# Will this change to a Trainium2 kernel pass its check?

The kernel runs 3 model parts in a row (pythia410, gru, glmedge) on the 8 cores of one Trainium2 chip. It is written with Tile and Bass and kept as a source tree under src/, which a build step joins into one file. The check builds it, runs it in the instruction-level simulator with the race detector on, and compares the outputs with a reference. The source before the change passes.

## The change

~~~diff
--- a/src/common/weave.py
+++ b/src/common/weave.py
@@ -2,12 +2,12 @@
     for s in stages:
         for _ in s:
             pass
-def phase(mains, timed=()):
+def phase(mains, timed=(), pace=1.0):
     clock, rows = 0.0, [[chain, whole, 0.0] for chain, whole in mains]
     due = sorted(((t, n, chain) for n, (chain, times) in enumerate(timed) for t in times), key=lambda x: x[:2])
     while rows or due:
         if due and (not rows or due[0][0] <= clock):
-            clock += next(due.pop(0)[2], 0.0)
+            clock += next(due.pop(0)[2], 0.0) * pace
             continue
         row = min(rows, key=lambda r: r[2] / r[1])
         cost = next(row[0], None)
@@ -15,5 +15,5 @@
             rows.remove(row)
         else:
             row[2] += cost
-            clock += cost
+            clock += cost * pace
 
--- a/src/glmedge/plan.py
+++ b/src/glmedge/plan.py
@@ -3,15 +3,19 @@
 from src.glmedge.config import B, G, KT
 BG = B * G
 def early():
-    return [("wkv", (P, KT, 256), BF16), ("kT", (P, B, 2, P), BF16), ("vc", (P, B, 2, P), BF16), ("kc", (P, 2, 4, 2, P), BF16), ("csb", (P, 2), BF16),
+    return [("wkv", (P, KT, 256), BF16), ("kT", (P, B, 2, P), BF16), ("vc", (P, B, 2, P), BF16), ("kc", (P, 2, 4, 2, P), BF16, (0, 3)), ("csb", (P, 2), BF16),
             ("csf", (P, 2), F32), ("swap", (P, 64, 2), BF16), ("rt", (P, P), BF16), ("sel", (BG, B), BF16), ("one", (P, 1), F32), ("ident32", (P, P), F32),
             ("yg", (P, CORES, 48), BF16), ("y", (P, CORES, B), BF16), ("sqy", (P, CORES, B), BF16), ("h", (P, KT, B), BF16),
             ("rs", (P, 3, B), F32), ("qkv", (P, 6, B), BF16), ("qT", (P, B, G), BF16), ("kn", (P, B), BF16), ("vn", (B, P), BF16),
-            ("pr", (P, B, G), F32), ("sT", (P, 2, BG), F32), ("mx", (BG, 2), F32), ("p", (BG, 257), F32), ("den", (BG, 2), F32),
-            ("pb", (BG, 257), BF16), ("pn", (BG, B), BF16), ("pT", (P, 2, BG), BF16), ("pnT", (B, BG), BF16),
-            ("mixb", (P, G, B), BF16), ("mixg", (P, CORES, BG), BF16), ("y2T", (P, 2, 48), BF16), ("y2b", (48, 256), BF16)]
+            ("pr", (P, B, G), F32), ("mx", (BG, 2), F32), ("den", (BG, 2), F32),
+            ("pn", (BG, B), BF16), ("pT", (P, 2, BG), BF16), ("pnT", (B, BG), BF16),
+            ("mixb", (P, G, B), BF16), ("y2T", (P, 2, 48), BF16)]
 def place(arena, at):
     t, end = arena.table("e", early(), at)
+    u, _ = arena.table("e", [("sT", (P, 2, BG), F32), ("p", (BG, 257), F32), ("pb", (BG, 257), BF16), ("mixg", (P, CORES, BG), BF16)],
+                          arena.at("e_kc"), (4, 9))
+    t |= u
+    t["y2b"] = arena.place("e_y2b", (48, 256), BF16, arena.at("p_xs"), (5, 9))
     t["wq"] = arena.place("e_wq", (P, KT, 512), BF16, arena.at("p_land"), (4, 9))
     t["wo"] = arena.place("e_wo", (P, KT, 256), BF16, arena.at("p_wup"), (5, 9))
     m = SimpleNamespace(**t)
--- a/src/gru/mlp.py
+++ b/src/gru/mlp.py
@@ -13,16 +13,18 @@
     a = dve.mark(dve.eng.scalar_tensor_tensor(m.x1b[:, 0:n], bank.f32(n), v.f32("g_b_o"), x, op0=ALU.add, op1=ALU.add))
     b = dve.mark(dve.eng.scalar_tensor_tensor(x1, bank.f32(n), v.f32("g_b_o"), x, op0=ALU.add, op1=ALU.add))
     bank.free = (b,)
-    m.xa_in, m.x1b_sent = X.x1.gather(m.xa[:, :, 0:n], m.x1b[:, 0:n], "R p t -> S p R t", a)
+    m.turn += 1
+    m.xa_in, m.x1b_sent = X.x1.gather(m.xa[:, m.turn % 2, :, 0:n], m.x1b[:, 0:n], "R p t -> S p R t", a)
     yield 8 * (0.004 + n * 0.00047)
 def norm(L, m, k, ring, s0, s1):
     pe, act, dve, n = L.pe, L.act, L.dve, (s1 - s0) * B
     bank = ring.take(pe)
     pe.wait(m.xa_in, k.ready)
-    a = pe.mark(chain(pe, bank.f32(n), [(k.avg[:], m.xa[:, i, 0:n]) for i in range(KT)]))
+    xa = m.xa[:, m.turn % 2, :, 0:n]
+    a = pe.mark(chain(pe, bank.f32(n), [(k.avg[:], xa[:, i, :]) for i in range(KT)]))
     c, sq = m.cc[:, :, 0:n], m.sq[:, :, 0:n]
     dve.wait(a)
-    a = dve.mark(dve.eng.tensor_tensor(c, m.xa[:, :, 0:n], bank.f32(n).unsqueeze(1).to_broadcast([P, KT, n]), op=ALU.subtract))
+    a = dve.mark(dve.eng.tensor_tensor(c, xa, bank.f32(n).unsqueeze(1).to_broadcast([P, KT, n]), op=ALU.subtract))
     bank.free = (a,)
     act.wait(a)
     b = act.mark(act.eng.square(sq, c))
@@ -49,13 +51,15 @@
         ins = act.eng.activation(m.hid[:, u, 0:n], out[:, u, :], ACT.Relu, bias=m.bup[:, u:u + 1])
     a = act.mark(ins)
     bank.free = (a,)
-    m.hg_in, m.hid_sent = X.hid.gather(m.hg[:, :, :, 0:n], m.hid[:, :, 0:n], "R p u t -> S p R u t", a)
+    m.hg_turn = 1 - m.hg_turn
+    m.hg_in, m.hid_sent = X.hid.gather(m.hg[:, m.hg_turn, :, :, 0:n], m.hid[:, :, 0:n], "R p u t -> S p R u t", a)
     yield 16 * (0.004 + n * 0.00047)
 def narrow(L, m, v, k, ring, X, S, y1d, yg, s0, s1):
     pe, act, dve, n = L.pe, L.act, L.dve, (s1 - s0) * B
     bank = ring.take(pe)
     pe.wait(m.hg_in, m.wdn_in)
-    a = pe.mark(chain(pe, bank.f32(n), [(m.wdn[:, i, :], m.hg[:, i // 2, i % 2, 0:n]) for i in range(2 * KT)]))
+    hg = m.hg[:, m.hg_turn]
+    a = pe.mark(chain(pe, bank.f32(n), [(m.wdn[:, i, :], hg[:, i // 2, i % 2, 0:n]) for i in range(2 * KT)]))
     dve.wait(a, m.yg_sent, *getattr(m, "y1b_read", ()))
     y = dve.mark(dve.eng.scalar_tensor_tensor(m.y1b[:, 0:n], bank.f32(n), v.f32("g_b_mdown"), m.x1[:, s0 * B:s1 * B], op0=ALU.add, op1=ALU.add))
     bank.free = (y,)
--- a/src/gru/plan.py
+++ b/src/gru/plan.py
@@ -6,14 +6,14 @@
     return [("win", (P, KT, 3, P), BF16), ("wbk", (P, KT, 3, P), BF16), ("wo", (P, KT, P), BF16), ("wup", (P, KT, 2 * P), BF16),
             ("wdn", (P, 2 * KT, P), BF16), ("bcol", (P, 3, B), BF16), ("h0", (B, 9, P), BF16), ("hT", (P, STEPS + 1, KT, B), BF16),
             ("th", (P, 2 * B), F32), ("mine", (P, 2, B), BF16), *gates, ("bup", (P, 2), F32),
-            ("x1", (P, STEPS * B), F32), ("x1b", (P, P), BF16), ("xa", (P, KT, P), BF16), ("cc", (P, KT, P), BF16),
-            ("sq", (P, KT, P), BF16), ("rs", (P, 3, P), F32), ("hid", (P, 2, P), BF16), ("hg", (P, CORES, 2, P), BF16),
+            ("x1", (P, STEPS * B), F32), ("x1b", (P, P), BF16), ("xa", (P, 2, KT, P), BF16), ("cc", (P, KT, P), BF16),
+            ("sq", (P, KT, P), BF16), ("rs", (P, 3, P), F32), ("hid", (P, 2, P), BF16), ("hg", (P, 2, CORES, 2, P), BF16),
             ("y1b", (P, P), BF16), ("rows", (P, P), BF16)]
 def place(arena, at):
     t, end = arena.table("g", table(), at)
     m = SimpleNamespace(**t)
     m.bank_free, m.sent, m.state_in, m.th_free, m.h_in = [None] * 2, [None] * 2, None, None, {}
     m.x1b_sent = m.hid_sent = m.yg_sent = None
-    m.rows_sent = ()
+    m.rows_sent, m.turn, m.hg_turn = (), 0, 0
     return m, end
 
--- a/src/pythia410/plan.py
+++ b/src/pythia410/plan.py
@@ -8,7 +8,7 @@
             ("vecb", (P, 38), BF16), ("vec", (P, 38), F32), ("cs", (P, 2, 8, NT), BF16), ("st", (P, 2, 2, 6), F32), ("mv", (P, 2, 2), F32), ("rs", (P, 2), F32), 
             ("fr", (P, 2, 4, 16), F32), ("m4", (P, 2, 4, 4, 8), F32), ("qb", (P, 2, 4, 64), BF16),
             ("wdn", (P, 4, D), BF16), ("wo", (P, D), BF16), ("qk", (66, 4, T), BF16), ("va", (P, NT, 2, 65), BF16),
-            ("mx", (P, 2, 2, 4), F32), ("nm", (P, 2, 2), BF16), ("xs", (P, CHUNKS, KT, 32), BF16), ("pT", (P, 4, NT, P), BF16, (1, 5)), ("rc", (P, 2, 2), F32),
+            ("mx", (P, 2, 2, 4), F32), ("nm", (P, 2, 2), BF16), ("xs", (P, CHUNKS, KT, 32), BF16, (0, 4)), ("pT", (P, 4, NT, P), BF16, (1, 5)), ("rc", (P, 2, 2), F32),
             ("mix", (P, 2, 2, 64), BF16), ("mixT", (P, 2, CH), BF16), ("hid", (P, 2, 4, CH), BF16),
             ("part", (P, CORES, CH), BF16, (1, 5)), ("recv", (P, CORES, CH), BF16),
             ("xc", (P, NT, P), BF16), ("y0T", (P, CH), BF16), ("odd", (P, 4, P), BF16), ("rowsT", (P, 2, P), BF16),
--- a/src/schedule.py
+++ b/src/schedule.py
@@ -19,24 +19,26 @@
     L, S, Q, k, p, ring = w.L, w.S, w.Q, w.k, w.p, w.ring
     loads.tokens(p, S, w.pi, w.pid, 0)
     loads.qkv_weights(p, S, w.pi)
-    loads.tokens(p, S, w.pi, w.pid, 1)
     loads.vectors(p, Q, w.pi)
     loads.small(p, Q, w.pi)
-    loads.up_weights(p, S, w.pi)
     A, B, C, U = norm(L, p, k, ring, w.X, 0), norm(L, p, k, ring, w.X, 1), qkv(L, p, k, ring, 0), up(L, p, ring, 0)
     warm(L, k, ring)
     run(A)
-    for c in range(3):
-        send(p, w.X, c)
+    send(p, w.X, 0)
+    S.lane.wait(p.xs_in[0])
+    loads.tokens(p, S, w.pi, w.pid, 1)
+    loads.up_weights(p, S, w.pi)
     S.lane.wait(p.land_in[0])
     loads.down_weights(p, S, w.pi)
     prepare.qkv(L, p, k, ring)
     prepare.angles(L, p, k, ring)
-    next(B)
     prepare.up(L, p, ring)
     run(spread(L, p, 0))
+    for c in (1, 2):
+        send(p, w.X, c, p.land_in[0])
     for stage in (C, C, U, C, U, C, U):
         next(stage)
+    next(B)
     prepare.constants(L, p, k)
     run(spread(L, p, 1), U, B, attend.peaks(L, p, k, ring, 0), attend.peaks(L, p, k, ring, 1))
 def others(w):
@@ -81,10 +83,13 @@
         yield from steps.step(w.L, w.g, w.X, s)
 def gru_rows(w):
     L, g, ring = w.L, w.g, w.ring
-    for s0, s1 in GROUPS:
-        yield from g_mlp.project(L, g, w.v, ring, w.X, w.p.odd, s0, s1)
+    for n, (s0, s1) in enumerate(GROUPS):
+        if n != 3:
+            yield from g_mlp.project(L, g, w.v, ring, w.X, w.p.odd, s0, s1)
         yield from g_mlp.norm(L, g, w.k, ring, s0, s1)
         yield from g_mlp.widen(L, g, ring, w.X, s0, s1)
+        if n == 2:
+            yield from g_mlp.project(L, g, w.v, ring, w.X, w.p.odd, *GROUPS[3])
         yield from g_mlp.narrow(L, g, w.v, w.k, ring, w.X, w.S, w.y1d, w.e.yg[:], s0, s1)
 def glm_keys(w):
     for q in range(2):
@@ -113,19 +118,21 @@
     loads.columns(p, S, w.pi, w.pid)
     phase(both(0), [(others(w), (5, 8, 9, 10))])
     g_loads.mlp(g, S, w.gi)
-    phase(both(1), [(C, (5, 7)), (T, (6,)), (K, (8, 15)), (G, (11, 11.2, 11.4, 12, 12.5)), (M, (14,))])
+    phase(both(1), [(C, (7, 9)), (T, (8,)), (K, (3, 13)), (G, (14, 14.2, 14.4, 15, 15.5)), (M, (12,))])
     e_loads.values(e, S, w.ei)
-    phase(both(2), [(G, (0, 0.2, 0.4, 1, 1.5)), (K, (3, 8, 13, 16)), (R, (4, 9, 11, 15)), (C, (5, 7)), (T, (6,)), (G, (11, 11.2, 11.4, 12, 12.5))])
+    phase(both(2), [(G, (2, 2.2, 2.4, 4, 4.5)), (K, (1, 6, 11, 16)), (C, (7, 9)), (T, (8,)), (R, (10,)), (G, (14, 14.2, 14.4, 15, 15.5)), (R, (16,))])
     e_loads.kv_weights(e, S, w.ei)
     e_loads.q_weights(e, S, w.ei, p.xT_in[4], p.xT_done[3])
-    phase(both(3), [(G, (0, 0.2, 0.4, 1, 1.5)), (R, (0, 2)), (R, (4, 9, 11, 15)), (C, (5, 7)), (G, (11, 11.2, 11.4, 12, 12.5))])
+    phase([(back(w, 3), backs(3))], [(R, (0, 3, 8, 9, 10)), (G, (1, 1.2, 1.4, 3, 3.5)), (C, (5.5, 6)), (G, (10, 10.2, 10.4, 10.6, 10.8))])
+    yield [(0, 0, 768), (1, 0, 64)]
+    F, B = front(w, 4), back(w, 4)
+    phase([(F, 10)], [(R, (0.2, 5, 7.5)), (G, (2, 2.1, 2.2, 3, 3.1)), (E, (1, 3.5, 3.6, 4, 4.5, 5, 5.5, 6)), (C, (8.5, 9)), (R, (11,))], 1.3)
     e_loads.out_weights(e, S, w.ei, p.xT_done[4])
-    yield [(0, 0, 768), (1, 0, 64)]
-    phase([(back(w, 4), backs(4))],
-          [(R, (0, 1)), (G, (0, 0.2, 0.4, 1, 1.5)), (C, (5, 6)), (E, (2, 3, 3, 3, 3, 3, 3, 3, 5, 5.5, 6, 7, 8)), (R, (4, 7, 8, 10)), (G, (8, 8.2, 8.4, 9, 9.5))])
-    phase([], [(R, (0, 1)), (E, (0, 1, 1)), (G, (2, 2, 2, 2, 2)), (C, (2.5,))])
+    phase([(B, backs(4))],
+          [(R, (0, 1)), (E, (0.5,)), (G, (3.5, 3.6, 3.7, 4, 4.1)), (E, (5, 6, 7.5)), (R, (8, 9, 9.5)), (G, (10, 10.1, 10.2, 11, 11.1)), (E, (11.5,)), (R, (12,)), (E, (13, 14))], 1.3)
+    phase([], [(R, (0, 1, 2, 3)), (C, (1.5, 2.5))])
     yield [(0, 768, 1024), (1, 64, 320)]
-    phase([], [(R, (3, 4, 5, 6, 7, 8)), (E, (3, 3.5, 4, 5, 6, 7)), (C, (3.5, 6))])
+    phase([], [(E, (0, 1, 2, 3)), (R, (3, 4, 5, 6, 7, 8))])
     run(C, G, K, R, E)
     yield [(0, 1024, 1280), (1, 320, 512), (2, 0, 48)]
 
~~~

## Review

The change places tiles of glmedge anew, doubles xa and hg of gru, gives xs of pythia410 a phase pair, and reorders sends and loads in src/schedule.py. How does the arena place a tile, and what does the extra pair such as (4, 9) mean?

~~~text
$ cat -n src/common/arena.py | sed -n '1,23p'
1	from math import prod
2	from src.common.names import BYTES, P
3	SIZE = 212800
4	class Arena:
5	    def __init__(self, nc, base):
6	        self.nc, self.base, self.regions = nc, base, []
7	    def place(self, name, shape, dtype, at, life):
8	        size = prod(shape[1:]) * BYTES[dtype]
9	        if at % 32 or at + size > SIZE:
10	            raise ValueError(f"{name}: bytes {at} to {at + size} of {SIZE}")
11	        for other, lo, hi, (first, last) in self.regions:
12	            if at < hi and lo < at + size and first <= life[1] and life[0] <= last:
13	                raise ValueError(f"{name} and {other} share bytes in one phase")
14	        self.regions.append((name, at, at + size, life))
15	        return self.nc.alloc_sbuf_tensor_at(name, [P, *shape[1:]] if shape[0] == P else list(shape), dtype, offset=self.base + at)
16	    def at(self, name):
17	        return next(lo for other, lo, _, _ in self.regions if other == name)
18	    def table(self, prefix, rows, at, life=(0, 9)):
19	        out = {}
20	        for name, shape, dtype, *own in rows:
21	            out[name] = self.place(f"{prefix}_{name}", shape, dtype, at, own[0] if own else life)
22	            at += -(-prod(shape[1:]) * BYTES[dtype] // 32) * 32
23	        return out, at
~~~

The arena rejects overlapping bytes only when declared phase pairs intersect, so its pairs are claims and not waits. In which order do the sends, loads and generators run before the change?

~~~text
$ cat -n src/schedule.py | sed -n '1,80p'
1	from src.common.weave import phase, run
2	from src.glmedge import attend as e_attend
3	from src.glmedge import loads as e_loads
4	from src.glmedge import prepare as e_prepare
5	from src.glmedge import project as e_project
6	from src.glmedge.output import output
7	from src.gru import loads as g_loads
8	from src.gru import mlp as g_mlp
9	from src.gru import prepare as g_prepare
10	from src.gru import steps
11	from src.gru.config import GROUPS
12	from src.pythia410 import attend, loads, prepare
13	from src.pythia410.down import down
14	from src.pythia410.ln import norm, send, spread, warm
15	from src.pythia410.qkv import qkv
16	from src.pythia410.total import total
17	from src.pythia410.up import up
18	def begin(w):
19	    L, S, Q, k, p, ring = w.L, w.S, w.Q, w.k, w.p, w.ring
20	    loads.tokens(p, S, w.pi, w.pid, 0)
21	    loads.qkv_weights(p, S, w.pi)
22	    loads.tokens(p, S, w.pi, w.pid, 1)
23	    loads.vectors(p, Q, w.pi)
24	    loads.small(p, Q, w.pi)
25	    loads.up_weights(p, S, w.pi)
26	    A, B, C, U = norm(L, p, k, ring, w.X, 0), norm(L, p, k, ring, w.X, 1), qkv(L, p, k, ring, 0), up(L, p, ring, 0)
27	    warm(L, k, ring)
28	    run(A)
29	    for c in range(3):
30	        send(p, w.X, c)
31	    S.lane.wait(p.land_in[0])
32	    loads.down_weights(p, S, w.pi)
33	    prepare.qkv(L, p, k, ring)
34	    prepare.angles(L, p, k, ring)
35	    next(B)
36	    prepare.up(L, p, ring)
37	    run(spread(L, p, 0))
38	    for stage in (C, C, U, C, U, C, U):
39	        next(stage)
40	    prepare.constants(L, p, k)
41	    run(spread(L, p, 1), U, B, attend.peaks(L, p, k, ring, 0), attend.peaks(L, p, k, ring, 1))
42	def others(w):
43	    L, k, v, g, e = w.L, w.k, w.v, w.g, w.e
44	    e_prepare.tables(L, e)
45	    g_loads.vectors(v, w.S, w.gi, w.pid)
46	    e_loads.vectors(v, w.S, w.ei)
47	    e_loads.angles(e, w.S, w.ei)
48	    yield 0.0
49	    v.turn(L, w.ring.take(L.pe), k.ident, k.ready)
50	    yield from g_prepare.state(L, g, v, k, w.ring)
51	    yield from e_prepare.rotation(L, e, k)
52	def front(w, c):
53	    L, p, ring = w.L, w.p, w.ring
54	    yield from qkv(L, p, w.k, ring, c)
55	    if c < 4:
56	        yield from spread(L, p, c + 1)
57	    yield from up(L, p, ring, c)
58	    for t in (2 * c, 2 * c + 1):
59	        yield from attend.peaks(L, p, w.k, ring, t)
60	def back(w, c):
61	    L, p, ring = w.L, w.p, w.ring
62	    for f in (attend.shift, attend.weights, attend.mix):
63	        for t in (2 * c, 2 * c + 1):
64	            yield from f(L, p, w.k, ring, t)
65	    yield from attend.turn_mix(L, p, w.k, ring, c)
66	    yield from down(L, p, ring, w.X, c)
67	def fronts(c):
68	    return 7.8 + 0.13 * (4 * c + 3)
69	def backs(c):
70	    return 5.5 + 0.23 * (4 * c + 3)
71	def late_sends(w):
72	    for c in (3, 4):
73	        send(w.p, w.X, c, w.p.recv_in[c - 3])
74	        yield 0.0
75	def close(w):
76	    for c in range(5):
77	        yield from total(w.L, w.p, w.k, w.ring, w.X, w.S, c, w.y0d)
78	def gru_steps(w):
79	    for s in range(8):
80	        yield from steps.drive(w.L, w.g, w.k, w.p.xg, w.p.xg_in, s)
~~~

begin sends three chunks before line 35. What do the remaining lines of src/schedule.py order?

~~~text
$ cat -n src/schedule.py | sed -n '78,130p'
78	def gru_steps(w):
79	    for s in range(8):
80	        yield from steps.drive(w.L, w.g, w.k, w.p.xg, w.p.xg_in, s)
81	        yield from steps.step(w.L, w.g, w.X, s)
82	def gru_rows(w):
83	    L, g, ring = w.L, w.g, w.ring
84	    for s0, s1 in GROUPS:
85	        yield from g_mlp.project(L, g, w.v, ring, w.X, w.p.odd, s0, s1)
86	        yield from g_mlp.norm(L, g, w.k, ring, s0, s1)
87	        yield from g_mlp.widen(L, g, ring, w.X, s0, s1)
88	        yield from g_mlp.narrow(L, g, w.v, w.k, ring, w.X, w.S, w.y1d, w.e.yg[:], s0, s1)
89	def glm_keys(w):
90	    for q in range(2):
91	        e_loads.keys(w.e, w.S, w.ei, q)
92	    for q in range(6):
93	        yield from e_prepare.keys(w.L, w.e, w.k, w.ring, q)
94	        if q < 4:
95	            e_loads.keys(w.e, w.S, w.ei, q + 2)
96	def glm(w):
97	    L, e, k, ring = w.L, w.e, w.k, w.ring
98	    yield from e_project.rms(L, e, w.v, k, ring, w.pid, w.g.yg_in)
99	    yield from e_project.project(L, e, ring)
100	    yield from e_project.rotate(L, e, k, ring)
101	    yield from e_attend.scores(L, e, k, ring)
102	    yield from e_attend.soft(L, e, k, ring)
103	    yield from e_attend.mix(L, e, ring, w.X)
104	    yield from output(L, e, k, ring, w.X, w.S, w.pid, w.y2d)
105	def parts(w):
106	    S, p, g, e = w.S, w.p, w.g, w.e
107	    C, G, R, K, E, M = close(w), gru_steps(w), gru_rows(w), glm_keys(w), glm(w), g_prepare.mlp(w.L, g, w.v, w.ring)
108	    T = late_sends(w)
109	    def both(c):
110	        return [(back(w, c), backs(c)), (front(w, c + 1), fronts(c + 1))]
111	    begin(w)
112	    g_loads.recurrent(g, S, w.gi, w.pid)
113	    loads.columns(p, S, w.pi, w.pid)
114	    phase(both(0), [(others(w), (5, 8, 9, 10))])
115	    g_loads.mlp(g, S, w.gi)
116	    phase(both(1), [(C, (5, 7)), (T, (6,)), (K, (8, 15)), (G, (11, 11.2, 11.4, 12, 12.5)), (M, (14,))])
117	    e_loads.values(e, S, w.ei)
118	    phase(both(2), [(G, (0, 0.2, 0.4, 1, 1.5)), (K, (3, 8, 13, 16)), (R, (4, 9, 11, 15)), (C, (5, 7)), (T, (6,)), (G, (11, 11.2, 11.4, 12, 12.5))])
119	    e_loads.kv_weights(e, S, w.ei)
120	    e_loads.q_weights(e, S, w.ei, p.xT_in[4], p.xT_done[3])
121	    phase(both(3), [(G, (0, 0.2, 0.4, 1, 1.5)), (R, (0, 2)), (R, (4, 9, 11, 15)), (C, (5, 7)), (G, (11, 11.2, 11.4, 12, 12.5))])
122	    e_loads.out_weights(e, S, w.ei, p.xT_done[4])
123	    yield [(0, 0, 768), (1, 0, 64)]
124	    phase([(back(w, 4), backs(4))],
125	          [(R, (0, 1)), (G, (0, 0.2, 0.4, 1, 1.5)), (C, (5, 6)), (E, (2, 3, 3, 3, 3, 3, 3, 3, 5, 5.5, 6, 7, 8)), (R, (4, 7, 8, 10)), (G, (8, 8.2, 8.4, 9, 9.5))])
126	    phase([], [(R, (0, 1)), (E, (0, 1, 1)), (G, (2, 2, 2, 2, 2)), (C, (2.5,))])
127	    yield [(0, 768, 1024), (1, 64, 320)]
128	    phase([], [(R, (3, 4, 5, 6, 7, 8)), (E, (3, 3.5, 4, 5, 6, 7)), (C, (3.5, 6))])
129	    run(C, G, K, R, E)
130	    yield [(0, 1024, 1280), (1, 320, 512), (2, 0, 48)]
~~~

Hazards: keys still in kc when sT, p, pb or mixg are written; y2b over xs; xs life and sends. What do send, norm, spread and warm wait on and write, since begin reorders them?

~~~text
$ cat -n src/pythia410/ln.py | sed -n '1,46p'
1	from src.common.names import ALU, BF16, P
2	from src.common.pe import turn
3	from src.pythia410.config import EPS, KT, D
4	def norm(L, m, k, ring, X, j):
5	    pe, act, dve = L.pe, L.act, L.dve
6	    e, n = dve.eng, (P, 32)[j]
7	    x = m.xin[0:n, j, :]
8	    dve.wait(*m.x_in[j])
9	    e.bn_stats(m.st[0:n, j, 0, :], x[:, 0:512])
10	    a = dve.mark(e.bn_stats(m.st[0:n, j, 1, :], x[:, 512:1024]))
11	    dve.wait(a)
12	    a = dve.mark(e.bn_aggr(m.mv[0:n, j, :], m.st[0:n, j].rearrange("p a s -> p (a s)")))
13	    dve.wait(a)
14	    a = dve.mark(e.tensor_scalar(m.rs[0:n, j:j + 1], m.mv[0:n, j, 1:2], EPS, None, op0=ALU.add))
15	    dve.wait(a)
16	    a = dve.mark(e.reciprocal(m.rs[0:n, j:j + 1], m.rs[0:n, j:j + 1]))
17	    act.wait(a)
18	    a = act.mark(act.eng.sqrt(m.rs[0:n, j:j + 1], m.rs[0:n, j:j + 1]))
19	    dve.wait(a)
20	    a = dve.mark(e.tensor_scalar(m.xh[0:n, j, :], x, m.mv[0:n, j, 0:1], m.rs[0:n, j:j + 1], op0=ALU.subtract, op1=ALU.mult))
21	    yield 0.0
22	    bank = ring.take(pe)
23	    pe.wait(a, k.ready)
24	    tx = bank.bf16(BF16, KT, n)
25	    for i in range(KT):
26	        ins = turn(pe, tx[:, i, :], m.xh[0:n, j, i:D:KT], k.ident)
27	    b = pe.mark(ins)
28	    act.wait(b)
29	    for i, c in enumerate(range(4) if j == 0 else (4,)):
30	        m.xs_in[c] = act.mark(act.eng.copy(m.xs[:, c], tx[:, :, 32 * i:32 * i + 32]))
31	    bank.free = (m.xs_in[c],)
32	    yield 0.3
33	def warm(L, k, ring):
34	    bank = ring.take(L.pe)
35	    L.pe.wait(k.ready)
36	    for _ in range(24):
37	        ins = L.pe.eng.matmul(bank.f32(4, P), k.ident[:], k.ones[:].unsqueeze(1).to_broadcast([P, 4, P]), start=True, stop=True)
38	    bank.free = (L.pe.mark(ins),)
39	def send(m, X, c, *after):
40	    m.land_in[c], _ = X.xhat.gather(m.land[:, c % 3], m.xs[:, c], "R p k t -> S p R k t", m.xs_in[c], *after)
41	def spread(L, m, c):
42	    dve = L.dve
43	    dve.wait(m.land_in[c], m.xT_done.get(c - 2))
44	    dst = m.xT[c % 2][:].rearrange("p k (r t) -> p r k t", t=32)
45	    m.xT_in[c] = dve.mark(dve.eng.tensor_copy(dst, m.land[:, c % 3]))
46	    yield 0.0
~~~

spread(c) needs land_in[c] when built, so late_sends at time 8 in both(1) and both(2) may come too late. Which costs and waits does qkv carry, so that the place of spread in front can be worked out?

~~~text
$ cat -n src/pythia410/qkv.py | sed -n '1,32p'
1	from src.common.names import ALU, BF16, P
2	from src.common.pe import chain, turn
3	from src.pythia410.config import KT
4	from src.pythia410.rope import rope
5	def qkv(L, m, k, ring, c):
6	    pe, act, dve = L.pe, L.act, L.dve
7	    add, ready = dve.eng.tensor_tensor, []
8	    for j in range(2):
9	        t = 2 * c + j
10	        bank = ring.take(pe)
11	        pe.wait(m.xT_in[c], m.wqkv_ready)
12	        m.wqkv_done = a = pe.mark(chain(pe, bank.f32(384), [(m.xT[c % 2][:, i, j * P:(j + 1) * P], m.wqkv[:, i, :]) for i in range(KT)]))
13	        s = bank.f32(6, 64)
14	        dve.wait(a, m.qb_free[j], m.bqkv_in)
15	        r = dve.mark(add(m.fr[:, j], s[:, 0:4, 0:16], m.bqkv[:, 0:4, 0:16], op=ALU.add))
16	        q = dve.mark(add(m.qb[:, j, :, 16:64], s[:, 0:4, 16:64], m.bqkv[:, 0:4, 16:64], op=ALU.add))
17	        m.v_in[t] = dve.mark(add(m.va[:, t, :, 0:64], s[:, 4:6, :], m.bqkv[:, 4:6, :], op=ALU.add))
18	        bank.free = (m.v_in[t],)
19	        ready.append((q, rope(L.pool, m, t, j, r)))
20	        yield 1.5
21	    for j in range(2):
22	        t = 2 * c + j
23	        bank = ring.take(pe)
24	        pe.wait(*ready[j])
25	        tq = bank.bf16(BF16, 4, P)
26	        for i in range(4):
27	            ins = turn(pe, tq[0:64, i, :], m.qb[:, j, i, :], k.ident)
28	        m.qb_free[j] = b = pe.mark(ins)
29	        act.wait(b)
30	        m.qk_in[t] = act.mark(act.eng.copy(m.qk[0:64, :, t * P:(t + 1) * P], tq[0:64]))
31	        bank.free = (m.qk_in[t],)
32	        yield 0.25
~~~

qkv costs 1.5, 1.5, 0.25, 0.25 before spread(3) needs land_in[3], and late_sends moved from 6 to 8, so the order hangs on the clock. Which costs do the attention stages yield, and which dictionaries do they read when built?

~~~text
$ cat -n src/pythia410/attend.py | sed -n '1,80p'
1	from src.common.names import ACT, ALU, AX, BF16, P
2	from src.common.pe import turn
3	from src.pythia410.config import SCALE
4	def peaks(L, m, k, ring, t):
5	    pe, dve, j, ts = L.pe, L.dve, t % 2, slice(t * P, (t + 1) * P)
6	    nk = (t + 1) * P
7	    n_c = -(-nk // 512)
8	    for h in range(2):
9	        for c in range(n_c):
10	            n = min(512, nk - c * 512)
11	            bank = ring.take(pe)
12	            s = bank.f32(n)
13	            pe.wait(m.qk_in[t])
14	            ins = pe.eng.matmul(s, m.qk[0:64, h, ts], m.qk[0:64, 2 + h, c * 512:c * 512 + n], start=True, stop=(c < n_c - 1))
15	            if c == n_c - 1:
16	                ins = pe.eng.matmul(s[:, n - P:n], k.ident[:], k.mask[:, 0, :], start=False, stop=True)
17	            a = pe.mark(ins)
18	            dve.wait(a, m.nm_free[j])
19	            if n_c == 1:
20	                b = dve.mark(dve.eng.tensor_reduce(m.nm[:, j, h:h + 1], s, axis=AX.X, op=ALU.max, negate=True))
21	            else:
22	                b = dve.mark(dve.eng.tensor_reduce(m.mx[:, j, h, c:c + 1], s, axis=AX.X, op=ALU.max))
23	            bank.free = (b,)
24	            yield 0.03 + n * 0.0005
25	        if n_c > 1:
26	            dve.wait(b)
27	            b = dve.mark(dve.eng.tensor_reduce(m.nm[:, j, h:h + 1], m.mx[:, j, h, 0:n_c], axis=AX.X, op=ALU.max, negate=True))
28	    m.nm_in[t] = b
29	def shift(L, m, k, ring, t):
30	    pe, act, j, ts = L.pe, L.act, t % 2, slice(t * P, (t + 1) * P)
31	    bank = ring.take(pe)
32	    pe.wait(m.nm_in[t])
33	    out = bank.bf16(BF16, P)[64:66, :]
34	    m.nm_free[j] = a = pe.mark(turn(pe, out, m.nm[:, j, :], k.ident))
35	    act.wait(a)
36	    m.nm_in[t] = act.mark(act.eng.copy(m.qk[64:66, 0:2, ts], out.unsqueeze(1).to_broadcast([2, 2, P])))
37	    bank.free = (m.nm_in[t],)
38	    yield 0.07
39	def weights(L, m, k, ring, t):
40	    pe, act, ts = L.pe, L.act, slice(t * P, (t + 1) * P)
41	    for h in range(2):
42	        slot = 2 * (t % 2) + h
43	        for j0 in range(0, t + 1, 4):
44	            jn = min(4, t + 1 - j0)
45	            bank = ring.take(pe)
46	            s = bank.f32(jn, P)
47	            pe.wait(m.nm_in[t], m.ones_in)
48	            for j in range(j0, j0 + jn):
49	                ins = pe.eng.matmul(s[:, j - j0, :], m.qk[0:66, 2 + h, j * P:(j + 1) * P], m.qk[0:66, h, ts], start=True, stop=(j != t))
50	                if j == t:
51	                    ins = pe.eng.matmul(s[:, j - j0, :], k.ident[:], k.mask[:, 1, :], start=False, stop=True)
52	            a = pe.mark(ins)
53	            act.wait(a, m.pT_free[slot])
54	            m.pT_in[slot] = act.mark(act.eng.activation(m.pT[:, slot, j0:j0 + jn, :], s, ACT.Exp, scale=SCALE))
55	            bank.free = (m.pT_in[slot],)
56	            yield 0.06 * jn
57	def mix(L, m, k, ring, t):
58	    pe, dve, r = L.pe, L.dve, t % 2
59	    bank = ring.take(pe)
60	    o = bank.f32(2, 65)
61	    for h in range(2):
62	        slot = 2 * r + h
63	        pe.wait(m.pT_in[slot], m.v_in[t], m.ones_in)
64	        for j in range(t + 1):
65	            ins = pe.eng.matmul(o[:, h, :], m.pT[:, slot, j, :], m.va[:, j, h, :], start=(j == 0), stop=(j == t))
66	        m.pT_free[slot] = a = pe.mark(ins)
67	        if h == 0:
68	            yield 0.055 * (t + 1)
69	    dve.wait(a)
70	    b = dve.mark(dve.eng.reciprocal(m.rc[:, r, :], o[:, :, 64]))
71	    dve.wait(b, m.mix_free[r])
72	    b = dve.mark(dve.eng.tensor_tensor(m.mix[:, r], o[:, :, 0:64], m.rc[:, r, :].unsqueeze(2).to_broadcast([P, 2, 64]), op=ALU.mult))
73	    bank.free = (b,)
74	    m.mix_in[t] = b
75	    yield 0.055 * (t + 1)
76	def turn_mix(L, m, k, ring, c):
77	    pe, dve = L.pe, L.dve
78	    bank = ring.take(pe)
79	    out = bank.bf16(BF16, 2, P)
80	    for j in range(2):
~~~

What does down wait on before it writes part and recv, and where is recv_in set?

~~~text
$ cat -n src/pythia410/down.py | sed -n '1,22p'
1	from src.common.names import CORES, P
2	from src.common.pe import chain
3	from src.pythia410.config import CH
4	def down(L, m, ring, X, c):
5	    pe, act, r = L.pe, L.act, c % 2
6	    for dd in range(CORES // 2):
7	        bank = ring.take(pe)
8	        s = bank.f32(2, CH)
9	        pe.wait(m.mixT_in[c], m.hid_in[c], *m.wdn_in)
10	        for a in range(2):
11	            cols = slice((2 * dd + a) * P, (2 * dd + a + 1) * P)
12	            ins = chain(pe, s[:, a, :], [(m.wo[:, cols], m.mixT[:, r, :])] + [(m.wdn[:, i, cols], m.hid[:, r, i, :]) for i in range(4)])
13	            if a == 0:
14	                yield 0.62
15	        b = pe.mark(ins)
16	        act.wait(b, m.part_sent)
17	        m.part_in[c] = act.mark(act.eng.copy(m.part[:, 2 * dd:2 * dd + 2, :], s))
18	        bank.free = (m.part_in[c],)
19	        yield 0.62
20	    m.mixT_free[r] = m.hid_free[r] = b
21	    m.recv_in[c], m.part_sent = X.part.swap(m.recv[:], m.part[:], "R p S t -> S p R t", m.part_in[c], m.xg_in.get(c - 1))
22	    yield 0.0
~~~

What does total read and send, and what guards recv between the chunks now that it runs later?

~~~text
$ cat -n src/pythia410/total.py | sed -n '1,34p'
1	from src.common.names import ACT, ALU, BF16, CORES, P
2	from src.common.pe import turn
3	from src.pythia410.config import CH
4	def total(L, m, k, ring, X, S, c, y0d):
5	    pe, act, dve = L.pe, L.act, L.dve
6	    bank = ring.take(pe)
7	    s = bank.f32(CH)
8	    pe.wait(m.xc_in, m.recv_in[c])
9	    for j in range(2):
10	        pe.eng.matmul(s[:, j * P:(j + 1) * P], m.xc[:, 2 * c + j, :], k.ident[:], start=(j == 0), stop=False)
11	    for i in range(CORES):
12	        ins = pe.eng.matmul(s, k.ident[:], m.recv[:, i, :], start=False, stop=(i == CORES - 1))
13	    a = pe.mark(ins)
14	    if c < 4:
15	        dve.wait(a)
16	        o = dve.mark(dve.eng.tensor_scalar(m.odd[:, c, :], s[:, 1:CH:2], m.bout[:], None, op0=ALU.add))
17	        m.xg_in[c], m.odd_sent = X.odd.gather(m.xg[:, :, c * P:(c + 1) * P], m.odd[:, c, :], "R p t -> S p R t", o)
18	        act.wait(o)
19	    act.wait(a, m.y_read)
20	    y = act.mark(act.eng.activation(m.y0T[:], s, ACT.Identity, bias=m.bout[:]))
21	    bank.free = (y,)
22	    yield 1.1
23	    bank = ring.take(pe)
24	    pe.wait(y)
25	    out = bank.bf16(BF16, 2, P)
26	    for j in range(2):
27	        ins = turn(pe, out[:, j, :], m.y0T[:, j * P:(j + 1) * P], k.ident)
28	    m.y_read = b = pe.mark(ins)
29	    act.wait(b, *m.rows_sent)
30	    r = act.mark(act.eng.copy(m.rowsT[:], out))
31	    bank.free = (r,)
32	    dst = y0d[2 * c * P:(2 * c + 2) * P, :].rearrange("(j p) (r c) -> p j r c", p=P, c=P)
33	    m.rows_sent = S.load(dst[:, :, 0, :], m.rowsT[:], r), X.first.send("y0", lambda rank: dst[:, :, rank, :], m.rowsT[:], r)
34	    yield 0.13
~~~

What does turn_mix cost?

~~~text
$ cat -n src/pythia410/attend.py | sed -n '76,87p'
76	def turn_mix(L, m, k, ring, c):
77	    pe, dve = L.pe, L.dve
78	    bank = ring.take(pe)
79	    out = bank.bf16(BF16, 2, P)
80	    for j in range(2):
81	        pe.wait(m.mix_in[2 * c + j])
82	        ins = turn(pe, out[:, j, :], m.mix[:, j].rearrange("p h e -> p (h e)"), k.ident)
83	    m.mix_free = [pe.mark(ins)] * 2
84	    dve.wait(m.mix_free[0], m.mixT_free[c % 2])
85	    m.mixT_in[c] = dve.mark(dve.eng.tensor_copy(m.mixT[:, c % 2, :], out.rearrange("p j t -> p (j t)")))
86	    bank.free = (m.mixT_in[c],)
87	    yield 0.13
~~~

Which costs does the keys stage of glmedge yield at time 3, and what reads kc?

~~~text
$ cat -n src/glmedge/prepare.py | sed -n '1,40p'
1	from src.common.names import ALU, BF16, P
2	from src.common.pe import turn
3	from src.glmedge.config import B, G
4	def tables(L, m):
5	    g, pool = L.pool.eng, L.pool
6	    a = [pool.mark(g.memset(m.swap[:], 0.0)), pool.mark(g.memset(m.one[:], 1.0)), pool.mark(g.memset(m.csb[:, 0:1], 1.0))]
7	    m.cs_clear = pool.mark(g.memset(m.csb[:, 1:2], 0.0))
8	    pool.wait(*a, m.cs_clear)
9	    g.affine_select(m.swap[:, :, 0], m.swap[:, :, 0], pattern=[[-2, 64]], compare_op=ALU.not_equal, fill=-1.0, base=-1, channel_multiplier=1)
10	    m.swap_in = pool.mark(g.affine_select(m.swap[:, :, 1], m.swap[:, :, 1], pattern=[[-2, 64]], compare_op=ALU.not_equal, fill=1.0, base=0, channel_multiplier=1))
11	    pool.wait(m.swap_in)
12	    pool.wait(pool.mark(g.memset(m.sel[:], 1.0)))
13	    pool.wait(pool.mark(g.affine_select(m.sel[:], m.sel[:], pattern=[[-G, B]], compare_op=ALU.is_ge, fill=0.0, base=0, channel_multiplier=1)))
14	    m.sel_in = pool.mark(g.affine_select(m.sel[:], m.sel[:], pattern=[[G, B]], compare_op=ALU.is_ge, fill=0.0, base=G - 1, channel_multiplier=-1))
15	    pool.wait(m.sel_in)
16	def rotation(L, m, k):
17	    dve = L.dve
18	    e = dve.eng
19	    dve.wait(*m.cs_in, m.swap_in, k.ready)
20	    e.tensor_copy(m.ident32[:], k.ident[:])
21	    a = dve.mark(e.tensor_copy(m.csf[:], m.csb[:]))
22	    dve.wait(a)
23	    a = dve.mark(e.tensor_scalar(m.rt[:], m.swap[:].rearrange("p i r -> p (i r)"), m.csf[:, 1:2], None, op0=ALU.mult))
24	    dve.wait(a)
25	    m.rt_in = dve.mark(e.scalar_tensor_tensor(m.rt[:], k.ident[:], m.csf[:, 0:1], m.rt[:], op0=ALU.mult, op1=ALU.add))
26	    yield 0.0
27	def keys(L, m, k, ring, q):
28	    pe, lane = L.pe, L.act if q % 2 else L.dve
29	    bank = ring.take(pe)
30	    pe.wait(m.kc_in[q], k.ready)
31	    out = bank.bf16(BF16, 8, P)
32	    for i in range(8):
33	        ins = turn(pe, out[:, i, :], m.kc[:, q % 2, i // 2, i % 2, :], k.ident)
34	    m.kc_free[q % 2] = a = pe.mark(ins)
35	    lane.wait(a)
36	    dst = m.kT[:, 4 * q:4 * q + 4].rearrange("p b j s -> p (b j) s")
37	    m.kT_in = lane.mark((lane.eng.copy if q % 2 else lane.eng.tensor_copy)(dst, out))
38	    m.kT_ins = getattr(m, "kT_ins", []) + [m.kT_in]
39	    bank.free = (m.kT_in,)
40	    yield 0.5
~~~

By the printed costs the clock in both(1) is 7.12 when spread(3) is next, so total fires at 7, lifts it to 8.22, and send(3) comes first; in both(2) 7.04 becomes 8.14. Which E stage first touches sT, p, pb and mixg?

~~~text
$ cat -n src/glmedge/attend.py | sed -n '1,72p'
1	from src.common.names import ACT, ALU, AX, BF16, P
2	from src.common.pe import turn
3	from src.glmedge.config import B, G, SCALE
4	from src.glmedge.plan import BG
5	def scores(L, m, k, ring):
6	    pe, act, dve = L.pe, L.act, L.dve
7	    dve.wait(m.qT_in, m.kn_in)
8	    pr = dve.mark(dve.eng.tensor_tensor(m.pr[:], m.qT[:], m.kn[:].unsqueeze(2).to_broadcast([P, B, G]), op=ALU.mult))
9	    bank = ring.take(pe)
10	    s = bank.f32(2, BG)
11	    pe.wait(m.qT_in, *m.kT_ins)
12	    for b in range(B):
13	        for j in range(2):
14	            ins = pe.eng.matmul(s[:, j, G * b:G * b + G], m.kT[:, b, j, :], m.qT[:, b, :], start=True, stop=True)
15	        if b == B // 2:
16	            yield 0.7
17	    a = pe.mark(ins)
18	    act.wait(a)
19	    a = act.mark(act.eng.copy(m.sT[:], s))
20	    bank.free = (a,)
21	    yield 0.7
22	    m.s = bank = ring.take(pe)
23	    s = bank.t[0:BG, 0:257]
24	    pe.wait(a, pr)
25	    for j in range(2):
26	        pe.eng.transpose(s[:, j * P:(j + 1) * P], m.sT[:, j, :], m.ident32[:])
27	    m.s_in = pe.mark(pe.eng.matmul(s[:, 256:257], m.pr[:].rearrange("p b g -> p (b g)"), m.one[:], start=True, stop=True))
28	    yield 0.7
29	def soft(L, m, k, ring):
30	    pe, act, dve = L.pe, L.act, L.dve
31	    e, s = dve.eng, m.s.t[0:BG, 0:257]
32	    dve.wait(m.s_in)
33	    a = dve.mark(e.tensor_reduce(m.mx[:, 0:1], s, axis=AX.X, op=ALU.max, negate=True))
34	    dve.wait(a)
35	    a = dve.mark(e.tensor_scalar(m.mx[:, 1:2], m.mx[:, 0:1], SCALE, None, op0=ALU.mult))
36	    act.wait(a)
37	    a = act.mark(act.eng.activation(m.p[:], s, ACT.Exp, bias=m.mx[:, 1:2], scale=SCALE, accum_out=m.den[:, 0:1]))
38	    m.s.free = (a,)
39	    dve.wait(a)
40	    a = dve.mark(e.reciprocal(m.den[:, 1:2], m.den[:, 0:1]))
41	    dve.wait(a)
42	    a = dve.mark(e.tensor_scalar(m.pb[:], m.p[:], m.den[:, 1:2], None, op0=ALU.mult))
43	    dve.wait(a, m.sel_in)
44	    b = dve.mark(e.tensor_tensor(m.pn[:], m.sel[:], m.pb[:, 256:257].to_broadcast([BG, B]), op=ALU.mult))
45	    bank = ring.take(pe)
46	    pe.wait(b)
47	    t = bank.t[:, :].bitcast(BF16)[:, 0:3 * BG].rearrange("p (j x) -> p j x", x=BG)
48	    for j in range(2):
49	        turn(pe, t[:, j, :], m.pb[:, j * P:(j + 1) * P], k.ident)
50	    a = pe.mark(turn(pe, t[0:B, 2, :], m.pn[:], k.ident))
51	    dve.wait(a)
52	    dve.mark(e.tensor_copy(m.pT[:], t[:, 0:2, :]))
53	    m.pT_in = dve.mark(e.tensor_copy(m.pnT[:], t[0:B, 2, :]))
54	    bank.free = (m.pT_in,)
55	    yield 0.3
56	def mix(L, m, ring, X):
57	    pe, dve = L.pe, L.dve
58	    bank = ring.take(pe)
59	    o = bank.f32(BG)
60	    pe.wait(m.pT_in, m.vn_in, *m.vc_in)
61	    pe.eng.matmul(o, m.vn[:], m.pnT[:], start=True, stop=False)
62	    for b in range(B):
63	        for j in range(2):
64	            ins = pe.eng.matmul(o[:, G * b:G * b + G], m.vc[:, b, j, :], m.pT[:, j, G * b:G * b + G], start=False, stop=(b == B - 1 and j == 1))
65	        if b == B // 2:
66	            yield 0.7
67	    a = pe.mark(ins)
68	    dve.wait(a)
69	    a = dve.mark(dve.eng.tensor_copy(m.mixb[:].rearrange("p g b -> p b g"), bank.f32(B, G)))
70	    bank.free = (a,)
71	    m.mixg_in, m.mixb_sent = X.mix.gather(m.mixg[:], m.mixb[:].rearrange("p g b -> p (g b)"), "R p x -> S p R x", a)
72	    yield 0.7
~~~

How many stages do rms, project and rotate yield before the stages of src/glmedge/attend.py, and what do they wait on?

~~~text
$ cat -n src/glmedge/project.py | sed -n '1,50p'
1	from src.common.names import ALU, BF16, CORES, P, bass
2	from src.common.norms import rsqrt
3	from src.common.pe import chain
4	from src.glmedge.config import B, EPS, G, KT
5	def rms(L, m, v, k, ring, pid, yg_in):
6	    pe, act, dve = L.pe, L.act, L.dve
7	    act.wait(yg_in)
8	    y = act.mark(act.eng.copy(m.y[:], m.yg[:, :, bass.ds((pid & 1) * B, B)]))
9	    act.wait(y)
10	    a = act.mark(act.eng.square(m.sqy[:], m.y[:]))
11	    dve.wait(y, v.ready)
12	    for i in range(2):
13	        ins = dve.eng.tensor_tensor(m.h[:, 8 * i:8 * i + 8, :], m.y[:], v.f32("e_g_a", 8 * i, 8).unsqueeze(2).to_broadcast([P, 8, B]), op=ALU.mult)
14	    m.h_in = dve.mark(ins)
15	    bank = ring.take(pe)
16	    pe.wait(a)
17	    a = pe.mark(chain(pe, bank.f32(B), [(k.avg[:], m.sqy[:, i, :]) for i in range(CORES)]))
18	    dve.wait(a)
19	    read, m.rs_in = rsqrt(dve, dve, m.rs[:, 2, :], bank.f32(B), EPS, [m.rs[:, i, :] for i in range(3)])
20	    bank.free = (read,)
21	    yield 0.3
22	def project(L, m, ring):
23	    pe, dve = L.pe, L.dve
24	    bank = ring.take(pe)
25	    out = bank.f32(6, B)
26	    for c in (4, 5, 0, 1, 2, 3):
27	        w = m.wkv[:, :, (c - 4) * P:(c - 3) * P] if c > 3 else m.wq[:, :, c * P:(c + 1) * P]
28	        pe.wait(m.h_in, *(m.wkv_in if c > 3 else m.wq_in))
29	        a = pe.mark(chain(pe, out[:, c, :], [(w[:, i, :], m.h[:, i, :]) for i in range(KT)]))
30	        yield 0.45
31	    dve.wait(a, m.rs_in)
32	    m.qkv_in = dve.mark(dve.eng.tensor_tensor(m.qkv[:], out, m.rs[:, 2, :].unsqueeze(1).to_broadcast([P, 6, B]), op=ALU.mult))
33	    bank.free = (m.qkv_in,)
34	    yield 0.0
35	def rotate(L, m, k, ring):
36	    pe, act, dve = L.pe, L.act, L.dve
37	    bank, other = ring.take(pe), ring.take(pe)
38	    pe.wait(m.qkv_in, m.rt_in)
39	    out = bank.f32(5, B)
40	    a = pe.mark(pe.eng.matmul(out, m.rt[:], m.qkv[:, 0:5, :], start=True, stop=True))
41	    vt = other.t[:, :].bitcast(BF16)[0:B, 0:P]
42	    b = pe.mark(pe.eng.transpose(vt, m.qkv[:, 5, :], k.ident[:]))
43	    dve.wait(a)
44	    m.qT_in = dve.mark(dve.eng.tensor_copy(m.qT[:].rearrange("p b g -> p g b"), out[:, 0:G, :]))
45	    m.kn_in = dve.mark(dve.eng.tensor_copy(m.kn[:], out[:, G, :]))
46	    bank.free = (m.kn_in,)
47	    act.wait(b)
48	    m.vn_in = act.mark(act.eng.copy(m.vn[:], vt))
49	    other.free = (m.vn_in,)
50	    yield 0.15
~~~

src/common/banks.py was not opened. Open hazard: how Ring.take treats a bank still held across a yield. Does the changed kernel pass?

## Verdict

1. The change shares kc and xs bytes, sends chunks 1 and 2 after land_in[0], and moves the timed stages.
2. send(3) and send(4) must be issued before spread(3) and spread(4), which read land_in. The clock of both(1) is 7.12 there; total at 7 lifts it to 8.22, past 8. In both(2) K and C lift it from 6.54 to 8.14. Both sends come first, send(3) narrowly.
3. The sixth keys stage is in both(2); sT is first written in the phase of back(4), after PE work later than the key transposes. y2b lies on chunk 0 of xs, sent in begin.
4. total(c-1) precedes the swap of down(c), so recv stays guarded.
5. Fifteen E stages precede output, after out_weights.
6. Open: src/common/banks.py. While the project bank is held one other take occurs, while m.s is held three; this is likely safe.

Forecast: passes.

## The check

~~~text
tile_stack_pythia410_gru_glmedge.py: 40 modules, 1315 lines
Relative error of output 0 in the simulator: 3.752e-03
Relative error of output 1 in the simulator: 5.029e-03
Relative error of output 2 in the simulator: 5.995e-03
1 passed
~~~

## What the pass rests on

The changed kernel passed. Project of group 3 now runs before narrow of group 2, so x1 of group 3 leaves without a wait on the hid messages of group 2. With one half of xa used for every group, does a peer's norm of group 2 meet that write?

The two halves of xa guard the norm of group 2 on each core. A peer sends x1 of group 3 after its own widen of group 2, and that orders only its own reads. The wait on hg_in, which needed every core's widen of group 2, now comes later, in narrow. With a step of 2, m.turn % 2 stays 0, so the x1 message of group 3 should land in the bytes that another core's norm of group 2 may still read: a data race on g_xa.

~~~diff
--- a/src/gru/mlp.py
+++ b/src/gru/mlp.py
@@ -13,7 +13,7 @@
     a = dve.mark(dve.eng.scalar_tensor_tensor(m.x1b[:, 0:n], bank.f32(n), v.f32("g_b_o"), x, op0=ALU.add, op1=ALU.add))
     b = dve.mark(dve.eng.scalar_tensor_tensor(x1, bank.f32(n), v.f32("g_b_o"), x, op0=ALU.add, op1=ALU.add))
     bank.free = (b,)
-    m.turn += 1
+    m.turn += 2
     m.xa_in, m.x1b_sent = X.x1.gather(m.xa[:, m.turn % 2, :, 0:n], m.x1b[:, 0:n], "R p t -> S p R t", a)
     yield 8 * (0.004 + n * 0.00047)
 def norm(L, m, k, ring, s0, s1):
~~~

The race detector should report RaceCondition on g_xa, between a remote write of x1 for group 3 and a PE or DVE read in norm of group 2 on another core.

~~~text
tile_stack_pythia410_gru_glmedge.py: 40 modules, 1315 lines
E   concourse.bass_interp.WorkerRaceCondition: Worker process crashed during simulation: 1 (exit code 1), 2 (exit code 1), 3 (exit code 1), 4 (exit code 1), 5 (exit code 1), 6 (exit code 1), 7 (exit code 1), 8 (exit code 1)
E   Worker 1 raised bass_rust.RaceCondition: Multi-core race on timed_kernel/g_xa_171: prior op issued by core 0, current op issued by core 2 (detected on core 0)
E   WRITE(timed_kernel/g_xa_171) without proper synchronization with prior op READ(timed_kernel/g_xa_171) which is core 0 PE instruction #1553, but this WRITE is only synchronized with core 0 PE instructions through #1499.
E   Prior Instruction I-9927 :  PE Matmult out=[dt.float32@bank0_set:[[512, 128], [1, 128]]] in=[dt.bfloat16@timed_kernel/g_xa_171_set+256:[[2048, 128], [1, 128]], dt.bfloat16@timed_kernel/k_avg_103_set:[[128, 128], [1, 128]]] start_tensor_calc=False stop_tensor_calc=False tile_size=(128, 128) tile_position=(0, 0)  layer=timed_kernel
E   Current Instruction I-10098 :  PL RemoteDMABroadcastHostgenTriggerAnt wait:S[lane_dve]>=305 out=[dt.bfloat16@timed_kernel/g_xa_171_set:[[2048, 128], [128, 8], [1, 64]]] in=[dt.bfloat16@timed_kernel/g_x1b_170_set:[[128, 128], [1, 64]]] contiguous_bytes=128 remote_sem=162 remote_sem_name=x1_arrive1 local_sem_update=SyncUpdate(sync_type='semaphore', id=164, ant_name='x1_sent1', update_mode='sem-add-imm', update_value=16, update_reg=None) src_stride_d=0 src_stride_i=262144 src_stride_j=0 dst_stride_s=256 dst_stride_i=262144 dst_stride_j=0 dim_i=128 dim_j=1 dst_shared=False cce=0 cce_dtype=0 replica_group_size=8 port_peer_only=False  layer=timed_kernel
E   Prior READ AP: PhysicalAccessPattern(ap=[[2048, 128], [1, 128]], offset=256, dtype=dt.bfloat16, dynamic_ap_info=None, memref='timed_kernel/g_xa_171', memsetref='timed_kernel/g_xa_171_set', shape_register=None, bass_ap=None)
E   Current WRITE AP: PhysicalAccessPattern(ap=[[2048, 128], [1, 64]], offset=256, dtype=dt.bfloat16, dynamic_ap_info=None, memref='timed_kernel/g_xa_171', memsetref='timed_kernel/g_xa_171_set', shape_register=None, bass_ap=None)
E   Shadow view of prior READ:1218
E   Shadow view of current WRITE:1030
E   Prior Instruction Traceback:
E     File "test_sim_stack_pythia410_gru_glmedge.py", line 1161, in test_tile_stack_pythia410_gru_glmedge
E       _rtest()
E     File "test_sim_stack_pythia410_gru_glmedge.py", line 867, in test_tile_stack_pythia410_gru_glmedge
E       _ret = tile_stack_pythia410_gru_glmedge_kernel(tc, ins, outs)
E     File "src/main.py:41, in tile_stack_pythia410_gru_glmedge_kernel
E       store(tc, w, outs, schedule__parts(w), tensors + [w.y0d, w.y1d, w.y2d])
E     File "src/main.py:56, in store
E       rows = next(parts)
E     File "src/schedule.py:131, in schedule__parts
E       common_weave__phase([(B, schedule__backs(4))],
E     File "src/common/weave.py:10, in common_weave__phase
E       clock += next(due.pop(0)[2], 0.0) * pace
E     File "src/schedule.py:89, in schedule__gru_rows
E       yield from gru_mlp__norm(L, g, w.k, ring, s0, s1)
E     File "src/gru/mlp.py:24, in gru_mlp__norm
E       a = pe.mark(common_pe__chain(pe, bank.f32(n), [(k.avg[:], xa[:, i, :]) for i in range(gru_config__KT)]))
E     File "src/common/pe.py:3, in common_pe__chain
E       ins = pe.eng.matmul(out, w, x, start=(first and i == 0), stop=(last and i == len(pairs) - 1))
E   Current Instruction Traceback:
E     File "test_sim_stack_pythia410_gru_glmedge.py", line 1161, in test_tile_stack_pythia410_gru_glmedge
E       _rtest()
E     File "test_sim_stack_pythia410_gru_glmedge.py", line 867, in test_tile_stack_pythia410_gru_glmedge
E       _ret = tile_stack_pythia410_gru_glmedge_kernel(tc, ins, outs)
E     File "src/main.py:41, in tile_stack_pythia410_gru_glmedge_kernel
E       store(tc, w, outs, schedule__parts(w), tensors + [w.y0d, w.y1d, w.y2d])
E     File "src/main.py:56, in store
E       rows = next(parts)
E     File "src/schedule.py:131, in schedule__parts
E       common_weave__phase([(B, schedule__backs(4))],
E     File "src/common/weave.py:10, in common_weave__phase
...
E       ins = g.remote_dma_broadcast_einops(dst, src, remote_sem=self.arrive[i], local_sem=self.sent[i], **how)
E     File "concourse/bass.py", line 830, in remote_dma_broadcast_einops
E   (The other workers' errors are in this exception's `raised`, and on stderr.)
1 failed
~~~

## Why

In src/schedule.py the project of group 3 now comes before the narrow of group 2, so its x1 message is issued before that narrow's wait on hg_in. In src/gru/mlp.py, m.turn % 2 sends this message to the half of g_xa that group 2 does not use. With m.turn stepping by 2, one half served every group, and the run failed with RaceCondition: core 2's write, on x1_arrive1, met core 0's PE read in norm. The runs do not isolate the second half of hg, the shared bytes of kc and xs, or the moved sends.

What held was either a hid wait between a group's norm and the next x1 message into the same bytes, or a separate half of xa where that wait came later; one half without that wait in between raced.

Read before the verdict: src/common/arena.py:1-23, src/schedule.py:1-80, src/schedule.py:78-130, src/pythia410/ln.py:1-46, src/pythia410/qkv.py:1-32, src/pythia410/attend.py:1-80, src/pythia410/down.py:1-22, src/pythia410/total.py:1-34, src/pythia410/attend.py:76-87, src/glmedge/prepare.py:1-40, src/glmedge/attend.py:1-72, src/glmedge/project.py:1-50.
